# Will this change to a Trainium2 kernel pass its check?

The kernel runs 3 model parts in a row (whispe, codegen350, persimmon) on the 8 cores of one Trainium2 chip. It is written with Tile and Bass and kept as a source tree under src/, which a build step joins into one file. The check builds it, runs it in the instruction-level simulator with the race detector on, and compares the outputs with a reference. The source before the change passes.

## The change

~~~diff
--- a/src/common/arena.py
+++ b/src/common/arena.py
@@ -36,7 +36,7 @@
     ("swap", [128, 128], BF), ("s16", [128, 16], F32), ("s32", [128, 32], F32), ("half", [128, 1], F32),
     ("veca", [9, 256], BF), ("vecb", [24, 256], BF), ("cola", [128, 4, 9], F32), ("colb", [128, 4, 24], F32),
     ("bd12", [33, 1024], BF),
-    ("tableq", [128, 4, 256], BF),
+    ("vecq", [128, 256], BF), ("spread", [128, 128], BF), ("tableq", [128, 4, 256], BF),
     ("cos", [128, 512], BF), ("sin", [128, 512], BF), ("rcos", [128, 4, 16], BF), ("rsin", [128, 4, 16], BF),
     ("stat1", [128, 6, 2, 6], F32), ("mv1", [128, 6, 2], F32), ("rstd1", [128, 6], F32),
     ("qn", [128, 768], BF), ("kn", [128, 768], BF), ("qa", [128, 2, 768], BF), ("ka", [128, 2, 768], BF), ("v", [128, 6, 2, 65], BF),
--- a/src/common/consts.py
+++ b/src/common/consts.py
@@ -1,4 +1,4 @@
-from src.common.kit import ALU, AX, BF, F32, row
+from src.common.kit import ALU, AX, BF, F32, row, rows_of
 def units(K):
     nc, m = K.nc, K.mem
     nc.gpsimd.memset(m.ident[:], 1.0)
@@ -24,6 +24,10 @@
         eng.memset(t[64:128].rearrange("p h t -> p (h t)").bitcast(F32), 0.0)
     nc.gpsimd.memset(m.ka[64:65, :, :], 1.0)
     nc.gpsimd.memset(m.v[:, :, :, 64:65], 1.0)
+    for a in range(4):
+        rows = rows_of(a)
+        unit = m.ident[rows, 32 * a : 32 * a + 4][0:4].unsqueeze(2).broadcast_to([4, 4, 32])
+        nc.gpsimd.tensor_copy(out=m.spread[rows][0:4].rearrange("p (j t) -> p j t", j=4), in_=unit)
 def vectors(K):
     nc, m, ins = K.nc, K.mem, K.ins
     w = lambda n: ins["whispe_" + n]
@@ -33,6 +37,8 @@
     load(m.veca[8:9, 0:128], row(w("b_q")))
     load(m.veca[8:9, 128:256], row(w("b_k")))
     load(m.bv1[:], row(w("b_v")))
+    for a, n in enumerate(("whispe_g_m", "whispe_b_m", "codegen350_g_a", "codegen350_b_a")):
+        load(m.vecq[rows_of(a)][0:4], ins[n].rearrange("(j c) -> j c", j=4))
     at = 0
     for n in ("whispe_b_up", "codegen350_b_up", "persimmon_b_up", "persimmon_g_m", "persimmon_b_m"):
         src = ins[n].rearrange("(r c) -> r c", c=256)
--- a/src/common/sems.py
+++ b/src/common/sems.py
@@ -7,7 +7,7 @@
     dv cmb cmo vr pw hq tq hs
     up ge dn ea ev
     fo yq
-    col colv tab
+    col colv tab tp4 tq4
     rq sw t2 r1 rr vt vtt ve
     sq fa fu bc br be bs bu
     f3 y3
--- a/src/common/vectors.py
+++ b/src/common/vectors.py
@@ -1,10 +1,12 @@
-from src.common.kit import BF
-from src.common.stream import landed
-from src.whispe.config import load
-def quad_tables(K, norm):
-    for a in (2 * norm, 2 * norm + 1):
-        for j in range(4):
-            K.dve.wait_ge(*landed(K, load(f"q{a}{j}")))
+from src.common.kit import BF, rows_of
+def quad_tables(K):
+    S, m = K.sem, K.mem
+    K.pe.wait_ge(S.mx, 12)
+    for a in range(4):
+        K.pe.matmul(m.bank(a)[:, 0:256], lhsT=m.spread[rows_of(a)][0:4], rhs=m.vecq[rows_of(a)][0:4], start=True, stop=True).then_inc(S.tp4, 1)
+    for a in (0, 2):
+        K.act.wait_ge(S.tp4, a + 2)
+        K.act.copy(out=m.tableq[:, a : a + 2, :], in_=m.bank(a, 2).rearrange("p (a c) -> p a c", a=2)[:, :, 0:256]).then_inc(S.tq4, 1)
 def later_vectors(K):
     S, m = K.sem, K.mem
     out = m.bank(7).bitcast(BF)
--- a/src/schedule.py
+++ b/src/schedule.py
@@ -89,20 +89,22 @@
             if (b, k) == (2, 3):
                 oproj.project(K, 0)
         attention.values(K, A, b, b, 4)
+        if b == 2:
+            vectors.quad_tables(K)
         attention.values(K, A, b, b, 5)
         if b == 0:
             exchange.wait_hello(K)
         oproj.deal_mix(K, b)
 def whispe_ffn(K):
     quadnorm.combine(K, 0)
-    vectors.quad_tables(K, 0)
     oproj.finish(K, 0)
     oproj.turn(K, 1)
     quadnorm.turn(K, 0, 0)
     oproj.project(K, 1)
     quadnorm.combine(K, 1)
     oproj.finish(K, 1)
-    consts.warm(K, 34, 0)
+    K.pe.wait_ge(K.sem.tq4, 2)
+    consts.warm(K, 30, 0)
     for m in range(4):
         ffn1.up(K, 0, m)
         if m == 1:
@@ -132,7 +134,6 @@
         ffn1.up(K, 2, m)
         if m == 1:
             quadnorm.combine(K, 3)
-            vectors.quad_tables(K, 1)
             norm2.finish(K, 0)
             fuse.chunk(K, 3)
     quadnorm.turn(K, 3, 0)
@@ -276,7 +277,6 @@
     stream.stream(K, first.load("wo0"), loads1.loads(K))
     stream.stream(K, second.load("wq"), loads2.loads(K))
     stream.stream(K, third.load("wu0"), loads3.loads(K))
-    K.sp.wait_ge(K.sem.r_p[3][1], exchange.HERE)
     landed_rows(K, K.sp, (0, 1), K.sem.got0)
 def layers(K):
     S, m = K.sem, K.mem
--- a/src/whispe/config.py
+++ b/src/whispe/config.py
@@ -2,10 +2,7 @@
 NAME = "whispe_"
 BLOCKS, TILES, CHUNKS = 3, 6, 8
 HEADS = Attention(keys=768, causal=False, piece0={0: 0, 1: 6, 2: 12}, score_banks=(0, 2), mix_bank=6)
-LOADS = [
-    *"x0 x1 wq x2 x3 wk wv x4 x5 wo0 wo1 wo2 wo3 xq0 xq1 xq2 xq3 wu0 wu1 wd0 wd1".split(),
-    *(f"q{a}{j}" for a in range(4) for j in range(4)),
-]
+LOADS = "x0 x1 wq x2 x3 wk wv x4 x5 wo0 wo1 wo2 wo3 xq0 xq1 xq2 xq3 wu0 wu1 wd0 wd1".split()
 def load(name):
     return LOADS.index(name)
 
--- a/src/whispe/loads.py
+++ b/src/whispe/loads.py
@@ -1,5 +1,5 @@
 import concourse.bass as bass
-from src.common.kit import quarter, row, rows_of
+from src.common.kit import quarter, rows_of
 from src.common.stream import by_chunk, chunked
 def first_loads(K):
     m, w = K.mem, lambda n: K.ins["whispe_" + n]
@@ -10,13 +10,11 @@
     m, w = K.mem, lambda n: K.ins["whispe_" + n]
     pid = K.sp.partition_id()
     mine = w("x").rearrange("(b s t) n -> s t b n", b=3, s=8)[bass.ds(pid, 1)].rearrange("o t b n -> (o t) b n")
-    tables = [K.ins[n] for n in ("whispe_g_m", "whispe_b_m", "codegen350_g_a", "codegen350_b_a")]
     wo, wu, wd = w("w_o").rearrange("(s p) n -> p s n", s=8), by_chunk(w("w_up")), w("w_down").rearrange("(k p) n -> p k n", p=128)
     return [
         *[(m.wo1[:, s : s + 2], wo[:, s : s + 2]) for s in range(0, 8, 2)],
         *[(m.xq[rows_of(j)], mine[:, :, quarter(j)]) for j in range(4)],
         *[(chunked(m.wu1[:])[:, j : j + 2], wu[:, j : j + 2]) for j in (0, 2)],
         *[(m.wd1[:, k : k + 2], wd[:, k : k + 2]) for k in (0, 2)],
-        *[(m.tableq[rows_of(j), a], row(v, 256 * j, 256).broadcast_to([32, 256])) for a, v in enumerate(tables) for j in range(4)],
     ]
 
--- a/src/whispe/oproj.py
+++ b/src/whispe/oproj.py
@@ -44,5 +44,7 @@
     quadnorm.read(K, b, m.z[:, b, :])
 def finish(K, b):
     m = K.mem
+    if b == 0:
+        K.dve.wait_ge(K.sem.tq4, 2)
     quadnorm.finish(K, b, m.z[:, b, :], m.tableq[:, 0, :], m.tableq[:, 1, :])
 
~~~

## Review

Nothing has been printed yet beyond the change itself, which replaces sixteen table loads by four matmuls and two copies. Where does the arena place vecq, spread and tableq, and which tiles share their bytes?

~~~text
$ cat -n src/common/arena.py | sed -n '1,80p'
1	from math import prod
2	from concourse import mybir
3	from src.common.kit import BF, F32
4	BASE, TOP = 16512, 229344
5	def lay(at, *rows):
6	    plan = {}
7	    for name, shape, dtype in rows:
8	        plan[name] = (shape, dtype, at)
9	        at += (prod(shape[1:]) * (4 if dtype == F32 else 2) + 31) // 32 * 32
10	    return plan, at
11	A, END_A = lay(
12	    BASE,
13	    ("x", [128, 6, 1024], BF), ("h1", [128, 8, 768], BF),
14	    ("wq1", [128, 8, 128], BF), ("wk1", [128, 8, 128], BF), ("wv1", [128, 8, 128], BF),
15	    ("bv1", [1, 128], BF), ("bo1", [1, 1024], BF),
16	)
17	A2, _ = lay(BASE, ("tmp3", [128, 2, 1024], BF))
18	A3, END_A3 = lay(BASE, ("wd3", [128, 8, 2048], BF))
19	B, END_B = lay(END_A, ("wo1", [128, 8, 1024], BF), ("wu1", [128, 8, 512], BF), ("wd1", [128, 4, 1024], BF))
20	B2, END_B2 = lay(
21	    END_A,
22	    ("w3", [128, 8, 1024], BF),
23	    ("turn_q", [128, 2, 256], BF), ("turn_1", [128, 2, 256], F32), ("turn_2", [128, 2, 256], F32), ("turn_v", [128, 256], BF),
24	    ("relu3", [128, 4, 256], F32), ("bd3", [1, 2048], BF), ("brow", [128, 1024], BF),
25	)
26	C, END_C = lay(
27	    END_B,
28	    ("wq2", [128, 8, 128], BF), ("wk2", [128, 8, 128], BF), ("wv2", [128, 8, 128], BF),
29	    ("wo2", [128, 1024], BF), ("wu2", [128, 8, 512], BF), ("wd2", [128, 4, 1024], BF),
30	)
31	D, END_D = lay(END_C, ("wu3", [128, 16, 1024], BF))
32	E, END_E = lay(
33	    END_D,
34	    ("ident", [128, 128], BF), ("ones", [128, 128], BF), ("sel", [128, 2, 32], BF),
35	    ("quad", [128, 4, 32], F32), ("mask_qk", [128, 128], BF), ("mask_kq", [128, 128], BF),
36	    ("swap", [128, 128], BF), ("s16", [128, 16], F32), ("s32", [128, 32], F32), ("half", [128, 1], F32),
37	    ("veca", [9, 256], BF), ("vecb", [24, 256], BF), ("cola", [128, 4, 9], F32), ("colb", [128, 4, 24], F32),
38	    ("bd12", [33, 1024], BF),
39	    ("tableq", [128, 4, 256], BF),
40	    ("cos", [128, 512], BF), ("sin", [128, 512], BF), ("rcos", [128, 4, 16], BF), ("rsin", [128, 4, 16], BF),
41	    ("stat1", [128, 6, 2, 6], F32), ("mv1", [128, 6, 2], F32), ("rstd1", [128, 6], F32),
42	    ("qn", [128, 768], BF), ("kn", [128, 768], BF), ("qa", [128, 2, 768], BF), ("ka", [128, 2, 768], BF), ("v", [128, 6, 2, 65], BF),
43	    ("mcol", [128, 2, 4], BF), ("mpart", [128, 2, 2], BF), ("pT", [128, 4, 2, 256], BF), ("rsum", [128, 4], F32),
44	    ("mix", [128, 5, 2, 128], BF), ("mixT", [128, 2, 256], BF), ("mixg", [32, 3, 8, 128], BF), ("mixgT", [128, 2, 8, 32], BF), ("xq", [128, 3, 256], BF), ("z", [128, 3, 256], F32),
45	    ("stat", [128, 6, 6], F32), ("mv", [128, 6, 2], F32), ("var", [128, 6], F32), ("rstd", [128, 6], F32),
46	    ("cent", [128, 2, 256], F32), ("hq", [128, 2, 256], BF), ("hT", [128, 6, 256], BF),
47	    ("every", [128, 3, 8, 256], BF), ("hid", [128, 2, 4, 256], BF), ("part", [128, 2, 2, 1024], BF), ("pe", [128, 3, 2, 1024], BF),
48	    ("y", [128, 5, 256], BF), ("y3", [128, 4, 128], BF),
49	)
50	E1, _ = lay(E["mixg"][2], ("bcol", [128, 16, 32], BF), ("bup3", [128, 8], F32))
51	E0, _ = lay(E["pe"][2], ("wide", [128, 2, 4, 128], BF))
52	PRELUDE = ("s16", "s32", "veca")
53	assert A3["wd3"][2] + 6 * 4096 <= A["wq1"][2]
54	assert END_A3 <= END_A and END_B2 <= END_B and END_E <= TOP, (END_A3 - END_A, END_B2 - END_B, END_E - TOP)
55	class Arena:
56	    def __init__(self, nc, stack):
57	        stack.enter_context(nc.sbuf_tensor("arena", [128, TOP - BASE], mybir.dt.uint8))
58	        self.psum = stack.enter_context(nc.psum_tensor("banks", [128, 8 * 512], F32))
59	        self.placed = []
60	        for plan in (A, A2, A3, B, B2, C, D, E, E0, E1):
61	            for name, (shape, dtype, at) in plan.items():
62	                t = nc.alloc_sbuf_tensor_at(name, shape, dtype, offset=at)
63	                setattr(self, name, t)
64	                if name not in PRELUDE:
65	                    self.placed.append(t)
66	    def bank(self, i, n=1):
67	        return self.psum[:, 512 * i : 512 * (i + n)]
~~~

In E (rows 32 to 49 before the change), the diff gives vecq (512 bytes) and spread (256 bytes) own slots; only placed E0 and E1 overlap E, at pe and mixg, and line 54 limits END_E. What does the schedule issue around whispe_ffn, and who waits near the removed lines?

~~~text
$ cat -n src/schedule.py | sed -n '80,150p'
80	                attention.score_half(K, A, r, r, T)
81	            if (b, k) in ((0, 5), (1, 3)):
82	                if b == 0:
83	                    K.pe.wait_ge(K.sem.colv, 1)
84	                attention.maxima_row(K, A, b + 1, b + 1, bank=7)
85	            if (b, k) == (1, 5):
86	                tables.turn(K)
87	            if (b, k) == (2, 2):
88	                oproj.turn(K, 0)
89	            if (b, k) == (2, 3):
90	                oproj.project(K, 0)
91	        attention.values(K, A, b, b, 4)
92	        attention.values(K, A, b, b, 5)
93	        if b == 0:
94	            exchange.wait_hello(K)
95	        oproj.deal_mix(K, b)
96	def whispe_ffn(K):
97	    quadnorm.combine(K, 0)
98	    vectors.quad_tables(K, 0)
99	    oproj.finish(K, 0)
100	    oproj.turn(K, 1)
101	    quadnorm.turn(K, 0, 0)
102	    oproj.project(K, 1)
103	    quadnorm.combine(K, 1)
104	    oproj.finish(K, 1)
105	    consts.warm(K, 34, 0)
106	    for m in range(4):
107	        ffn1.up(K, 0, m)
108	        if m == 1:
109	            quadnorm.turn(K, 1, 1)
110	            oproj.turn(K, 2)
111	        if m == 2:
112	            oproj.project(K, 2)
113	    ffn1.down_first(K, 0)
114	    quadnorm.combine(K, 2)
115	    oproj.finish(K, 2)
116	    pieces1(K, 0)
117	    deal1(K, 0)
118	    for m in range(4):
119	        ffn1.up(K, 1, m)
120	        if m == 0:
121	            quadnorm.turn(K, 2, 2)
122	        if m % 2:
123	            fuse.chunk(K, m // 2)
124	    ffn1.down_first(K, 1)
125	    fuse.chunk(K, 2)
126	    pieces1(K, 1)
127	    deal1(K, 1)
128	    out1.add(K, 0)
129	    norm2.read(K, 0)
130	    fuse.columns(K)
131	    for m in range(4):
132	        ffn1.up(K, 2, m)
133	        if m == 1:
134	            quadnorm.combine(K, 3)
135	            vectors.quad_tables(K, 1)
136	            norm2.finish(K, 0)
137	            fuse.chunk(K, 3)
138	    quadnorm.turn(K, 3, 0)
139	    fuse.chunk(K, 4)
140	    ffn1.down_first(K, 2)
141	    out1.add(K, 1)
142	    norm2.read(K, 1)
143	    pieces1(K, 2)
144	    quadnorm.combine(K, 4)
145	    norm2.finish(K, 1)
146	def pieces1(K, b):
147	    for n, T in ffn1.PIECES:
148	        ffn1.down(K, b, n, T)
149	def deal1(K, b):
150	    for n in range(2):
~~~

Lines 91 and 92 show that quad_tables would run between values 4 and values 5 of batch 2, after oproj.project 0 at line 90. Which engine frees banks 0 to 3 in attention, and what does the mx count mean there?

~~~text
$ cat -n src/common/attention.py | sed -n '1,80p'
1	from dataclasses import dataclass
2	from src.common.kit import ACT, ALU, AX, BF, block, heads
3	SCALE = 0.125
4	@dataclass(frozen=True)
5	class Attention:
6	    keys: int
7	    causal: bool
8	    piece0: dict
9	    score_banks: tuple
10	    mix_bank: int
11	    def chunks(self, b):
12	        return min(2 * b + 2, self.keys // 128) if self.causal else self.keys // 128
13	    def first(self, b, k):
14	        return max(0, 128 * k - 256 * b) if self.causal else 0
15	def score_half(K, A, r, b, T, banks=None, after=None):
16	    S, m, banks = K.sem, K.mem, banks or A.score_banks
17	    q0 = 256 * b + 128 * T
18	    top = q0 + 128 if A.causal else A.keys
19	    out = [m.bank(banks[h], 2 if A.keys > 512 else 1) for h in range(2)]
20	    K.pe.wait_ge(S.mx, 4 * r + 2 * T if after is None else after)
21	    spans = [(k, min(top, k + 512)) for k in range(0, top, 512)]
22	    for k0, k1 in spans:
23	        for h in range(2):
24	            last = not A.causal and k1 == top
25	            ins = K.pe.matmul(out[h][:, k0:k1], lhsT=m.qn[heads(h), q0 : q0 + 128], rhs=m.kn[heads(h), k0:k1], start=True, stop=not A.causal or k1 < top)
26	            if last:
27	                ins.then_inc(S.sc, 1)
28	    if A.causal:
29	        for h in range(2):
30	            K.pe.matmul(out[h][:, q0:top], lhsT=m.ident[:], rhs=m.mask_qk[:], start=False, stop=True).then_inc(S.sc, 1)
31	    K.dve.wait_ge(S.sc, 4 * r + 2 * T - 2)
32	    width = 1024 if A.keys > 512 else 512
33	    step = (banks[1] - banks[0]) * 512 // width
34	    first = banks[0] * 512 // width
35	    both = m.psum[:].rearrange("q (x k) -> q x k", k=width)[:, first : first + step + 1 : step, 0:top]
36	    K.dve.tensor_reduce(out=m.mcol[:, r % 2, T::2], in_=both, axis=AX.X, op=ALU.max, negate=True).then_inc(S.mx, 2)
37	def maxima_row(K, A, r, b, bank=None):
38	    S, m, n = K.sem, K.mem, A.piece0[r]
39	    out = m.bank(4 + n % 2 if bank is None else bank).bitcast(BF)[64:65, 0:512]
40	    K.pe.wait_ge(S.mx, 4 * r + 4)
41	    if n >= 2 and bank is None:
42	        K.pe.wait_ge(S.ex, n - 1)
43	    for i in range(4):
44	        ins = K.pe.transpose(out[:, 128 * i : 128 * i + 128], m.mcol[:, r % 2, i : i + 1], m.ident[:])
45	    ins.then_inc(S.mr, 1)
46	    K.act.wait_ge(S.mr, r + 1)
47	    K.act.copy(out=m.qa[64:65, :, block(b)], in_=out.rearrange("o (h q) -> o h q", h=2)).then_inc(S.mq, 1)
48	def piece(K, A, r, b, k):
49	    S, m, n, f = K.sem, K.mem, A.piece0[r] + k, A.first(b, k)
50	    bank = m.bank(4 + n % 2)
51	    if k == 0:
52	        K.pe.wait_ge(S.mq, r + 1)
53	    if n >= 2:
54	        K.pe.wait_ge(S.ex, n - 1)
55	    diagonal = A.causal and 128 * k >= 256 * b
56	    K.pe.matmul(bank[:, 0:256], lhsT=m.ident[:], rhs=m.qn[:, 0:256], start=True, stop=True)
57	    for h in range(2):
58	        at = 256 * h + f
59	        ins = K.pe.matmul(bank[:, at : 256 * h + 256], lhsT=m.ka[:, h, 128 * k : 128 * k + 128], rhs=m.qa[:, h, 256 * b + f : 256 * b + 256], start=True, stop=not diagonal)
60	        if diagonal:
61	            ins = K.pe.matmul(bank[:, at : at + 128], lhsT=m.ident[:], rhs=m.mask_kq[:], start=False, stop=True)
62	    ins.then_inc(S.s2, 1)
63	    K.act.wait_ge(S.s2, n + 1)
64	    if n >= 4:
65	        K.act.wait_ge(S.av, n - 3)
66	    both = bank.rearrange("k (h q) -> k h q", h=2)
67	    K.act.activation(out=m.pT[:, n % 4, :, f:256], in_=both[:, :, f:256], func=ACT.Exp, scale=SCALE).then_inc(S.ex, 1)
68	def values(K, A, r, b, k):
69	    S, m, n = K.sem, K.mem, A.piece0[r] + k
70	    bank = m.bank(A.mix_bank)
71	    K.pe.wait_ge(S.ex, n + 1)
72	    if k == 0 and r:
73	        K.pe.wait_ge(S.mix, r)
74	        if r == 4:
75	            K.pe.wait_ge(S.mg, 4)
76	    for T in range(2):
77	        if A.causal and 128 * k >= 256 * b + 128 * (T + 1):
78	            continue
79	        for h in range(2):
80	            ins = K.pe.matmul(
~~~

The schedule does not show who increments mx, nor the other counters of this change. Which lines in src increment or wait on mx, r_p and got0?

~~~text
$ grep -rnE '(S|sem|K\.sem)\.(mx|tq4|tp4|got0|r_p|tab)\b|HERE' src
src/schedule.py:205:    K.pool.wait_ge(K.sem.r_p[3][1], exchange.HERE)
src/schedule.py:279:    K.sp.wait_ge(K.sem.r_p[3][1], exchange.HERE)
src/schedule.py:280:    landed_rows(K, K.sp, (0, 1), K.sem.got0)
src/schedule.py:284:    done = {(S.got0, 1): [K.y0[:, :]], (S.got0b, 1): [K.y0b[:, :]], (S.got1, 1): [K.y1[:, :]], **{(S.got2[n], 1): [K.y2[n][:, :]] for n in range(4)}, (S.fin, 2): [*(t[:] for t in m.placed), m.psum[:]]}
src/common/fold.py:1:from src.common.exchange import HERE, place_rows
src/common/fold.py:11:        K.pe.wait_ge(S.r_p[f][n], HERE)
src/common/quadnorm.py:1:from src.common.exchange import HERE, gather
src/common/quadnorm.py:53:    return K.sem.r_h[q], HERE
src/common/attention.py:20:    K.pe.wait_ge(S.mx, 4 * r + 2 * T if after is None else after)
src/common/attention.py:36:    K.dve.tensor_reduce(out=m.mcol[:, r % 2, T::2], in_=both, axis=AX.X, op=ALU.max, negate=True).then_inc(S.mx, 2)
src/common/attention.py:40:    K.pe.wait_ge(S.mx, 4 * r + 4)
src/common/exchange.py:2:HERE, SHARED, SENT = 16, 32, 16
src/common/exchange.py:6:    K.pool.wait_ge(K.sem.hello, HERE)
src/whispe/ffn.py:38:    ffn.deal(K, b, n, mem.pe[:, b, :, half], mem.part[:, b % 2, :, half], S.r_p[b][n], (S.sent_p0, S.sent_p1)[b % 2])
src/whispe/qkv.py:74:        K.dve.tensor_tensor(out=cols, in0=cols, in1=m.mpart[:], op=ALU.min).then_inc(S.mx, 4)
src/whispe/oproj.py:3:from src.common.exchange import HERE, deal_tokens
src/whispe/oproj.py:21:    K.pe.wait_ge(S.r_mix[b], HERE)
src/persimmon/loads.py:1:from src.common.exchange import HERE
src/persimmon/loads.py:19:        out[at] = (*out[at], (getattr(S, name), HERE))
src/persimmon/out.py:1:from src.common.exchange import HERE, SHARED, place_rows
src/persimmon/out.py:20:    K.pe.wait_ge(S.r_l[n], HERE)
src/codegen350/tables.py:22:    ins.then_inc(S.tab, 1)
src/codegen350/tables.py:23:    K.dve.wait_ge(S.tab, 1)
src/codegen350/ffn.py:53:    ffn.deal(K, i, n, mem.pe[:, b, :, half], mem.part[:, b, :, half], S.r_p[i][n], (S.sent_p0, S.sent_p1)[b])
~~~

Hazards now open: reuse of PSUM banks 0 to 3, the tq4 order for other readers of tableq, matmul base partition 96, prelude-to-critical ordering of vecq and spread, the semaphore budget, and the removed r_p wait. What do the loading and waiting functions in the rest of the schedule do, near the removed r_p wait?

~~~text
$ cat -n src/schedule.py | sed -n '225,304p'
225	def heads2(K, b):
226	    qkv2.project(K, b)
227	    qkv2.take(K, b)
228	    qkv2.rotate(K, b)
229	    qkv2.turn_values(K, b)
230	def pieces2(K, b):
231	    for n in range(2):
232	        for T in range(2):
233	            ffn2.down(K, b, n, T)
234	        ffn2.deal(K, b, n)
235	def persimmon(K):
236	    fuse.bias_rows(K)
237	    fuse.bias_sum(K)
238	    for m in range(8):
239	        ffn3.up(K, m)
240	        if m % 2:
241	            ffn3.relu(K, m - 1)
242	            ffn3.relu(K, m)
243	        if m == 2:
244	            out2.add(K, 0)
245	            out2.send(K, 0)
246	    landed_rows(K, K.pool, (2,), K.sem.got0b)
247	    landed_rows(K, K.pool, (3, 4), K.sem.got1)
248	    for n in range(4):
249	        for T in range(2):
250	            ffn3.down_first(K, n, T)
251	            if n and T:
252	                out3.add(K, n - 1)
253	                if n < 3:
254	                    out3.send(K, n - 1)
255	            if n >= 2 and T:
256	                out3.landed_on(K, K.dve, n - 2)
257	            ffn3.down(K, n, T)
258	    out3.send(K, 2)
259	    out3.add(K, 3)
260	    out3.send(K, 3)
261	def landed_rows(K, eng, folds, got):
262	    for f in folds:
263	        eng.wait_ge(K.sem.r_y[f], SHARED)
264	    eng.nop().then_inc(got, 1)
265	def finish(K):
266	    S = K.sem
267	    K.pool.wait_ge(S.sent, 23 * SENT)
268	    K.pool.wait_ge(S.sent_p0, 6 * SENT)
269	    K.pool.wait_ge(S.sent_p1, 4 * SENT)
270	    out3.landed_on(K, K.dve, 2)
271	    out3.landed_on(K, K.act, 3)
272	    K.pool.nop().then_inc(S.fin, 1)
273	    K.act.nop().then_inc(S.fin, 1)
274	def weights(K):
275	    stream.stream(K, 0, loads1.first_loads(K))
276	    stream.stream(K, first.load("wo0"), loads1.loads(K))
277	    stream.stream(K, second.load("wq"), loads2.loads(K))
278	    stream.stream(K, third.load("wu0"), loads3.loads(K))
279	    K.sp.wait_ge(K.sem.r_p[3][1], exchange.HERE)
280	    landed_rows(K, K.sp, (0, 1), K.sem.got0)
281	def layers(K):
282	    S, m = K.sem, K.mem
283	    prelude(K)
284	    done = {(S.got0, 1): [K.y0[:, :]], (S.got0b, 1): [K.y0b[:, :]], (S.got1, 1): [K.y1[:, :]], **{(S.got2[n], 1): [K.y2[n][:, :]] for n in range(4)}, (S.fin, 2): [*(t[:] for t in m.placed), m.psum[:]]}
285	    with K.tc.tile_critical(name="layers", done=done):
286	        weights(K)
287	        whispe_heads(K)
288	        whispe_rounds(K)
289	        whispe_ffn(K)
290	        codegen(K)
291	        persimmon(K)
292	        finish(K)
293	    K.sp.dma_start(out=K.outs[0][0:512, :], in_=K.y0[:, :])
294	    K.sp.dma_start(out=K.outs[0][512:768, :], in_=K.y0b[:, :])
295	    K.sp.dma_start(out=K.outs[1][:, :], in_=K.y1[:, :])
296	    for n in range(4):
297	        K.sp.dma_start(out=K.outs[2][:, 512 * n : 512 * n + 512], in_=K.y2[n][:, :])
~~~

Which banks and waits do the oproj functions use just after the new matmuls?

~~~text
$ cat -n src/whispe/oproj.py | sed -n '1,60p'
1	from src.common import quadnorm
2	from src.common.attention import mix
3	from src.common.exchange import HERE, deal_tokens
4	from src.common.kit import ALU, BF, quarter, rows_of
5	from src.common.stream import landed
6	from src.whispe.config import HEADS, load
7	def deal_mix(K, b):
8	    S, m = K.sem, K.mem
9	    mix(K, HEADS, b, b)
10	    K.pool.wait_ge(S.mix, b + 1)
11	    deal_tokens(K, m.mixg[:, b], m.mix[:, b], S.r_mix[b])
12	def turn(K, b):
13	    S, m = K.sem, K.mem
14	    out = quadnorm.chain_bank(K, b).bitcast(BF)[:, 640:896]
15	    if b == 0:
16	        K.pe.wait_ge(S.colv, 2)
17	    elif b == 1:
18	        K.pe.wait_ge(S.mix, 3)
19	    else:
20	        K.pe.wait_ge(S.hs, 1)
21	    K.pe.wait_ge(S.r_mix[b], HERE)
22	    for s in range(8):
23	        ins = K.pe.transpose(out[:, 32 * s : 32 * s + 32], m.mixg[:, b, s, :], m.ident[0:32, 0:32])
24	    ins.then_inc(S.mt, 1)
25	    K.dve.wait_ge(S.mt, b + 1)
26	    K.dve.tensor_copy(out=m.mixgT[:, b % 2], in_=out.rearrange("p (s t) -> p s t", s=8)).then_inc(S.mg, 1)
27	def project(K, b):
28	    S, m, out = K.sem, K.mem, quadnorm.chain_bank(K, b)[:, 0:256]
29	    if b == 0:
30	        for j in range(4):
31	            K.dve.wait_ge(*landed(K, load(f"xq{j}")))
32	    K.pe.wait_ge(S.mg, b + 1)
33	    for j in range(4):
34	        K.pe.matmul(out[rows_of(j)], lhsT=m.ones[0:1, 0:32], rhs=m.bo1[0:1, quarter(j)], start=True, stop=False)
35	    for s in range(8):
36	        if b == 0 and s % 2 == 0:
37	            K.pe.wait_ge(*landed(K, load(f"wo{s // 2}")))
38	        for j in range(4):
39	            ins = K.pe.matmul(out[rows_of(j)], lhsT=m.mixgT[:, b % 2, s, :], rhs=m.wo1[:, s, quarter(j)], start=False, stop=s == 7)
40	    ins.then_inc(S.zp, 1)
41	    K.dve.wait_ge(S.zp, b + 1)
42	    K.dve.tensor_tensor(out=m.z[:, b, :], in0=out, in1=m.xq[:, b, :], op=ALU.add).then_inc(S.zc, 1)
43	    K.dve.wait_ge(S.zc, b + 1)
44	    quadnorm.read(K, b, m.z[:, b, :])
45	def finish(K, b):
46	    m = K.mem
47	    quadnorm.finish(K, b, m.z[:, b, :], m.tableq[:, 0, :], m.tableq[:, 1, :])
~~~

The schedule shows quadnorm.combine and quadnorm.turn ahead of the PE wait on tq4. Which banks does quadnorm write, and which engines read the gain and bias tables?

~~~text
$ cat -n src/common/quadnorm.py | sed -n '1,70p'
1	from src.common.exchange import HERE, gather
2	from src.common.kit import ALU, BF, EPS
3	DV0 = 12
4	def chain_bank(K, q):
5	    return K.mem.bank(7 if q in (0, 2) else 6)
6	def read(K, q, src):
7	    S, st, mv = K.sem, K.mem.stat[:, q, :], K.mem.mv[:, q, :]
8	    K.dve.bn_stats(out=st, in_=src).then_inc(S.dv, 1)
9	    K.dve.wait_ge(S.dv, DV0 + 4 * q + 1)
10	    K.dve.bn_aggr(out=mv, in_=st).then_inc(S.dv, 1)
11	    K.dve.wait_ge(S.dv, DV0 + 4 * q + 2)
12	    K.dve.scalar_tensor_tensor(out=mv[:, 1:2], in0=mv[:, 0:1], scalar=mv[:, 0:1], in1=mv[:, 1:2], op0=ALU.mult, op1=ALU.add).then_inc(S.cmb, 1)
13	def combine(K, q):
14	    S, m = K.sem, K.mem
15	    K.pe.wait_ge(S.cmb, q + 1)
16	    K.pe.matmul(chain_bank(K, q)[:, 256:258], lhsT=m.quad[:].rearrange("k j t -> k (j t)"), rhs=m.mv[:, q, :], start=True, stop=True).then_inc(S.cmo, 1)
17	def finish(K, q, src, gain=None, bias=None):
18	    S, m = K.sem, K.mem
19	    mom = chain_bank(K, q)[:, 256:258]
20	    cent, out, var, rstd = m.cent[:, q % 2, :], m.hq[:, q % 2, :], m.var[:, q : q + 1], m.rstd[:, q : q + 1]
21	    K.dve.wait_ge(S.cmo, q + 1)
22	    K.dve.tensor_scalar(out=var, in0=mom[:, 0:1], scalar1=mom[:, 0:1], scalar2=mom[:, 1:2], op0=ALU.mult, op1=ALU.subtract).then_inc(S.dv, 1)
23	    K.dve.wait_ge(S.dv, DV0 + 4 * q + 3)
24	    K.dve.tensor_scalar(out=var, in0=var, scalar1=-1.0, scalar2=EPS, op0=ALU.mult, op1=ALU.add).then_inc(S.vr, 1)
25	    K.pool.wait_ge(S.vr, q + 1)
26	    K.pool.tensor_tensor(out=rstd, in0=var, in1=m.half[:], op=ALU.pow).then_inc(S.pw, 1)
27	    if gain is not None:
28	        K.dve.scalar_tensor_tensor(out=cent, in0=src, scalar=mom[:, 0:1], in1=gain, op0=ALU.subtract, op1=ALU.mult).then_inc(S.dv, 1)
29	        K.dve.wait_ge(S.dv, DV0 + 4 * q + 4)
30	    K.dve.wait_ge(S.pw, q + 1)
31	    if q >= 2:
32	        K.dve.wait_ge(S.tq, q - 1)
33	    if gain is not None:
34	        K.dve.scalar_tensor_tensor(out=out, in0=cent, scalar=rstd, in1=bias, op0=ALU.mult, op1=ALU.add).then_inc(S.hq, 1)
35	    else:
36	        K.dve.tensor_scalar(out=out, in0=src, scalar1=mom[:, 0:1], scalar2=rstd, op0=ALU.subtract, op1=ALU.mult).then_inc(S.hq, 1)
37	def turn(K, q, slot):
38	    S, m = K.sem, K.mem
39	    out = chain_bank(K, q).bitcast(BF)[:, 640:896]
40	    K.pe.wait_ge(S.hq, q + 1)
41	    for u in range(2):
42	        t = K.pe.transpose(out[:, 128 * u : 128 * u + 128], m.hq[:, q % 2, u:256:2], m.ident[:])
43	    t.then_inc(S.tq, 1)
44	    K.act.wait_ge(S.tq, q + 1)
45	    K.act.copy(out=m.hT[:, q, :], in_=out).then_inc(S.hs, 1)
46	    K.pool.wait_ge(S.hs, q + 1)
47	    gather(K, m.every[:, slot], m.hT[:, q, :], S.r_h[q])
48	def gathered(K, slot, c):
49	    j, u = divmod(c, 2)
50	    at = 32 * (4 * u + j)
51	    return K.mem.every[:, slot, :, at : at + 32]
52	def arrived(K, q):
53	    return K.sem.r_h[q], HERE
~~~

Quadnorm lines 27 to 36 read the gain and bias on DVE, chains staying in banks 6 and 7. Which lines in the codegen350 folder use banks, tableq or landed?

~~~text
$ grep -rnE 'bank\(|tableq|landed\(|LOADS|LOAD0|def load|index|\.ring' src/codegen350
src/codegen350/norm.py:7:    quadnorm.finish(K, 3 + b, m.y[:, b, :], m.tableq[:, 2, :], m.tableq[:, 3, :])
src/codegen350/config.py:2:from src.whispe.config import LOADS as BEFORE
src/codegen350/config.py:7:LOADS = "wq wk wv wo wu0 wu1 wu2 wu3 wd0 wd1 wd2 wd3".split()
src/codegen350/config.py:10:def load(name):
src/codegen350/config.py:11:    return len(BEFORE) + LOADS.index(name)
src/codegen350/tables.py:15:    out = m.bank(7).bitcast(BF)
src/codegen350/ffn.py:11:            K.pe.wait_ge(*landed(K, load(f"wu{j}")))
src/codegen350/ffn.py:21:    out = m.bank(HEADS.mix_bank).bitcast(BF)[:, 640:896]
src/codegen350/ffn.py:36:            K.pe.wait_ge(*landed(K, load(name)))
src/codegen350/loads.py:2:def loads(K):
src/codegen350/qkv.py:15:    outs = (m.bank(2)[:, 0:256], m.bank(2)[:, 256:512], m.bank(3)[:, 0:256])
src/codegen350/qkv.py:18:        K.pe.wait_ge(*landed(K, load(("wq", "wk", "wv")[x])))
src/codegen350/qkv.py:30:        K.act.copy(out=m.turn_q[:, x, :], in_=m.bank(2)[:, 256 * x : 256 * x + 256]).then_inc(S.rq, 1)
src/codegen350/qkv.py:32:    K.act.copy(out=m.turn_v[:], in_=m.bank(3)[:, 0:256]).then_inc(S.vt, 1)
src/codegen350/qkv.py:44:        K.pe.matmul(m.bank(4 + x)[:, 0:256], lhsT=m.swap[:], rhs=m.turn_q[:, x, :], start=True, stop=True).then_inc(S.sw, 1)
src/codegen350/qkv.py:48:        K.dve.tensor_tensor(out=m.turn_1[:, x, :], in0=m.bank(4 + x)[:, 0:256], in1=m.sin[:, block(b)], op=ALU.mult).then_inc(S.r1, 1)
src/codegen350/qkv.py:59:    out = m.bank(3).bitcast(BF)[:, 512:768]
~~~

The lines read so far do not show whether a matmul operand may start at partition 96. What do the documentation pages say on start partitions of matmul operands and of engine accesses?

~~~text
$ grep -rnE '[Pp]artition.*\b(32|64|96)\b|start partition|tile_position' docs
(library or docs, not printed)
~~~

The prelude stands outside the tile_critical of schedule line 285, and no printed line shows what orders vecq and spread with it. Where do the pages define tile_critical and its waits on earlier accesses?

~~~text
$ grep -rnE tile_critical docs
(library or docs, not printed)
~~~

The pages list 0, 32, 64 and 96 as the operand starts from which Bass derives the tile of a matmul, and codegen350/norm.py line 7 reads tables 2 and 3 through quadnorm.finish, so on DVE. The search pointed to docs/trainium-docs/programming-models/02-tile.md lines 118 to 140. What does a section with done wait for on entry?

~~~text
$ cat -n docs/trainium-docs/programming-models/02-tile.md | sed -n '78,157p'
(library or docs, not printed)
~~~

The page says a done section makes each instruction wait for earlier work on its tensors, so prelude loads of vecq should be covered. The mx 4 increment at qkv.py line 74 lacks its context. Which order do the qkv score and maxima steps give for batch 0?

~~~text
$ cat -n src/whispe/qkv.py | sed -n '10,80p'
10	    project_qk(K, b)
11	    project_v(K, b)
12	def project_qk(K, b):
13	    S, m, o = K.sem, K.mem, bank_qk(K, b)
14	    if b == 2:
15	        K.pe.wait_ge(S.qe, 3)
16	    for x, (w, name) in enumerate(((m.wq1, "wq"), (m.wk1, "wk"))):
17	        K.pe.wait_ge(*landed(K, load(name)))
18	        for c in range(8):
19	            if x == 0:
20	                wait_chunk(K, b, c)
21	            ins = K.pe.matmul(o[:, 256 * x : 256 * x + 256], lhsT=w[:, c, :], rhs=m.h1[:, c, block(b)], start=c == 0, stop=c == 7)
22	        ins.then_inc(S.q, 1)
23	def project_v(K, b):
24	    S, m = K.sem, K.mem
25	    K.pe.wait_ge(*landed(K, load("wv")))
26	    for T in range(2):
27	        out, at = bank_v(K, b)[:, 128 * T : 128 * T + 128], 256 * b + 128 * T
28	        K.pe.matmul(out, lhsT=m.ones[0:1, 0:128], rhs=m.bv1[:], start=True, stop=False)
29	        for c in range(8):
30	            ins = K.pe.matmul(out, lhsT=m.h1[:, c, at : at + 128], rhs=m.wv1[:, c, :], start=False, stop=c == 7)
31	    ins.then_inc(S.q, 1)
32	def keep(K, b, x):
33	    S, m = K.sem, K.mem
34	    K.act.wait_ge(S.q, 3 * b + max(x + 1, 2))
35	    if x == 2:
36	        K.act.copy(out=m.v[:, 2 * b : 2 * b + 2, :, 0:64], in_=bank_v(K, b).rearrange("p (T h c) -> p T h c", T=2, h=2)).then_inc(S.qe, 1)
37	        return
38	    dst, apart = ((m.qn, m.qa), (m.kn, m.ka))[x]
39	    bias = m.cola[:, 2 + x, 8:9]
40	    out = dst[:, block(b)]
41	    src = bank_qk(K, b)[:, 256 * x : 256 * x + 256]
42	    if x == 0:
43	        out, src = halves_first(out), src.rearrange("q (s T p) -> q s T p", s=8, T=2)
44	    K.act.activation(out=out, in_=src, func=ACT.Identity, bias=bias).then_inc(S.qe, 1)
45	    if b == 0:
46	        K.pool.wait_ge(S.pw1, 6)
47	    K.pool.wait_ge(S.qe, 3 * b + x + 1)
48	    for h in range(2):
49	        K.pool.tensor_copy(out=apart[0:64, h, block(b)], in_=dst[heads(h), block(b)]).then_inc(S.aug, 1)
50	FIRST_BANKS = ((2, 3), (5, 7))
51	def first_scores(K, part):
52	    S, m = K.sem, K.mem
53	    k0, k1 = ((0, 512), (512, 768))[part]
54	    K.pe.wait_ge(S.qe, (6, 8)[part])
55	    if part == 0:
56	        K.pe.wait_ge(S.hev, 16)
57	    for T in range(2):
58	        if part:
59	            K.pe.wait_ge(S.mp, T + 1)
60	        for h in range(2):
61	            ins = K.pe.matmul(
62	                m.bank(FIRST_BANKS[T][h])[:, 0 : k1 - k0], lhsT=m.qn[heads(h), 128 * T : 128 * T + 128], rhs=m.kn[heads(h), k0:k1], start=True, stop=True
63	            )
64	        ins.then_inc(S.sc0, 1)
65	    for T in range(2):
66	        K.dve.wait_ge(S.sc0, 2 * part + T + 1)
67	        a, b = FIRST_BANKS[T]
68	        both = m.psum[:].rearrange("q (x k) -> q x k", k=512)[:, a : b + 1 : b - a, 0 : k1 - k0]
69	        out = m.mcol[:, 0, T::2] if part else m.mpart[:, T]
70	        K.dve.tensor_reduce(out=out, in_=both, axis=AX.X, op=ALU.max, negate=True).then_inc(S.mp, 1)
71	    if part:
72	        K.dve.wait_ge(S.mp, 4)
73	        cols = m.mcol[:, 0, :].rearrange("q (h T) -> q T h", h=2)
74	        K.dve.tensor_tensor(out=cols, in0=cols, in1=m.mpart[:], op=ALU.min).then_inc(S.mx, 4)
~~~

Banks 0 to 3 columns 0 to 255 and both table uses resolve on the printed lines. Placement and the removed r_p wait were followed on printed lines too; whether the semaphores tp4 and tq4 fit stays open. Does the changed kernel pass the check?

## Verdict

1. The change replaces sixteen broadcast loads of tableq, guarded by landed waits on DVE, with four PE matmuls from vecq and spread and two ACT copies.
2. Memory: vecq (512 bytes) and spread (256) have own slots in E; summing the rows gives END_E 227360 + 768 = 228128, below TOP 229344.
3. Prelude: by 02-tile.md, under done each body instruction is held back until earlier work on its own tensors is through, which covers the loads and the spread copies.
4. Banks 0 to 3: mx reaches 12 as 4 (qkv.py 74) + 4 * 2 (attention.py 36), after the last whispe score reduction. The matmuls write columns 0 to 255, within what score_half wrote. Until the PE wait on tq4, values, oproj and quadnorm use banks 6 and 7; warm follows that wait.
5. Matmul order: ACT waits tp4 at 2 and 4 across four row tiles. qkv.py 60 to 64 already signals two row tiles with one increment, so in-order completion is likely accepted. Base partition 96 is among the starts that the pages list.
6. Readers: quadnorm.py 28 and 34 read tables on DVE, after its tq4 wait in oproj.finish 0, norm2 included.
7. Removed r_p wait: y0 stays guarded by r_y 0 and 1 before got0.
8. Open: the semaphore limit for two more names; a refusal is unlikely.

Forecast: passes.

## The check

~~~text
tile_stack_whispe_codegen350_persimmon.py: 33 modules, 1406 lines
Relative error of output 0 in the simulator: 3.332e-03
Relative error of output 1 in the simulator: 4.742e-03
Relative error of output 2 in the simulator: 5.692e-03
1 passed
~~~

## What the pass rests on

The check passed, with the largest printed relative error 5.692e-03 on output 2, so the semaphore budget sufficed. The DVE wait on tq4 in oproj.finish stands out, since quadnorm.py lines 28 and 34 read the tables on DVE. Does the race detector report the ACT copies against those reads once that wait is gone?

The DVE wait on tq4 at 2 in oproj.finish for b 0 orders the ACT copies into tableq before the DVE reads of gain and bias in quadnorm.finish. For b 0, the DVE waits on other engines that remain there, on cmo from PE and pw from the pool engine, follow the matmuls but not the ACT copies, and the PE wait on tq4 comes after combine 1. Without the DVE wait, the kernel should fail with a data race on tableq between an ACT write and a DVE read.

~~~diff
--- a/src/whispe/oproj.py
+++ b/src/whispe/oproj.py
@@ -44,7 +44,5 @@
     quadnorm.read(K, b, m.z[:, b, :])
 def finish(K, b):
     m = K.mem
-    if b == 0:
-        K.dve.wait_ge(K.sem.tq4, 2)
     quadnorm.finish(K, b, m.z[:, b, :], m.tableq[:, 0, :], m.tableq[:, 1, :])
 
~~~

The build likely succeeds and the simulator stops with a RaceCondition on tableq, between the ACT copy in vectors.py and the DVE scalar_tensor_tensor in quadnorm.py line 28 for batch 0.

~~~text
tile_stack_whispe_codegen350_persimmon.py: 33 modules, 1404 lines
E   concourse.bass_interp.WorkerRaceCondition: Worker process crashed during simulation: 1 (exit code 1), 2 (exit code 1), 3 (exit code 1), 4 (exit code 1), 5 (exit code 1), 6 (exit code 1), 7 (exit code 1), 8 (exit code 1)
E   Worker 1 raised bass_rust.RaceCondition: Single-core race (core 0)
E   READ(timed_kernel/tableq_138) without proper synchronization with prior op WRITE(timed_kernel/tableq_138) which is Activation instruction #70, but this READ is only synchronized with Activation instructions through #69.
E   Prior Instruction I-1178 : ACT TensorCopy wait:S[tp4]>=2 out=[dt.bfloat16@timed_kernel/tableq_138_set:[[1024, 128], [1, 512]]] in=[dt.float32@banks_set:[[4096, 128], [512, 2], [1, 256]]]  update:S[tq4]++1 layer=timed_kernel
E   Current Instruction I-1200 : DVE TensorScalarPtr out=[dt.float32@timed_kernel/cent_165_set:[[512, 128], [1, 256]]] in=[dt.float32@timed_kernel/z_160_set:[[768, 128], [1, 256]], dt.float32@banks_set+3840:[[4096, 128], [1, 1]], dt.bfloat16@timed_kernel/tableq_138_set:[[1024, 128], [1, 256]]] op0=AluOpType.subtract reverse0=False op1=AluOpType.mult reverse1=False apply_transpose=False is_tensor_scalar_addr=False is_scalar_tensor_tensor=True is_tensor_tensor_scan=False negate_second_output=False  update:S[dv]++1 layer=timed_kernel
E   Prior WRITE AP: PhysicalAccessPattern(ap=[[1024, 128], [1, 512]], offset=0, dtype=dt.bfloat16, dynamic_ap_info=None, memref='timed_kernel/tableq_138', memsetref='timed_kernel/tableq_138_set', shape_register=None, bass_ap=None)
E   Current READ AP: PhysicalAccessPattern(ap=[[1024, 128], [1, 256]], offset=0, dtype=dt.bfloat16, dynamic_ap_info=None, memref='timed_kernel/tableq_138', memsetref='timed_kernel/tableq_138_set', shape_register=None, bass_ap=None)
E   Shadow view of prior WRITE:700
E   Shadow view of current READ:732
E   Prior Instruction Traceback:
E     File "test_sim_stack_whispe_codegen350_persimmon.py", line 1161, in test_tile_stack_whispe_codegen350_persimmon
E       _rtest()
E     File "test_sim_stack_whispe_codegen350_persimmon.py", line 867, in test_tile_stack_whispe_codegen350_persimmon
E       _ret = tile_stack_whispe_codegen350_persimmon_kernel(tc, ins, outs)
E     File "src/main.py:24, in tile_stack_whispe_codegen350_persimmon_kernel
E       schedule__layers(K)
E     File "src/schedule.py:288, in schedule__layers
E       schedule__whispe_rounds(K)
E     File "src/schedule.py:93, in schedule__whispe_rounds
E       common_vectors__quad_tables(K)
E     File "src/common/vectors.py:9, in common_vectors__quad_tables
E       K.act.copy(out=m.tableq[:, a : a + 2, :], in_=m.bank(a, 2).rearrange("p (a c) -> p a c", a=2)[:, :, 0:256]).then_inc(S.tq4, 1)
E   Current Instruction Traceback:
E     File "test_sim_stack_whispe_codegen350_persimmon.py", line 1161, in test_tile_stack_whispe_codegen350_persimmon
E       _rtest()
E     File "test_sim_stack_whispe_codegen350_persimmon.py", line 867, in test_tile_stack_whispe_codegen350_persimmon
E       _ret = tile_stack_whispe_codegen350_persimmon_kernel(tc, ins, outs)
E     File "src/main.py:24, in tile_stack_whispe_codegen350_persimmon_kernel
E       schedule__layers(K)
E     File "src/schedule.py:289, in schedule__layers
E       schedule__whispe_ffn(K)
E     File "src/schedule.py:100, in schedule__whispe_ffn
E       whispe_oproj__finish(K, 0)
E     File "src/whispe/oproj.py:47, in whispe_oproj__finish
E       common_quadnorm__finish(K, b, m.z[:, b, :], m.tableq[:, 0, :], m.tableq[:, 1, :])
E     File "src/common/quadnorm.py:28, in common_quadnorm__finish
E       K.dve.scalar_tensor_tensor(out=cent, in0=src, scalar=mom[:, 0:1], in1=gain, op0=common_kit__ALU.subtract, op1=common_kit__ALU.mult).then_inc(S.dv, 1)
E   caused by RuntimeError: in instruction I-1200: OpDebugInfo(OpDebugInfoData { op_name: None, tensorizer_id: None, filename: Some("tile_stack_whispe_codegen350_persimmon.py"), lineno: Some(349), bass_funcname: Some("common_quadnorm__finish"), kernel_name: Some("test_tile_stack_whispe_codegen350_persimmon:timed_kernel"), 
E   (The other workers' errors are in this exception's `raised`, and on stderr.)
1 failed
~~~

## Why

In src/common/vectors.py, PE fills columns 0 to 255 of PSUM banks 0 to 3, and two ACT copies take them into tableq, each incrementing tq4. In src/whispe/oproj.py, finish for b 0 makes DVE wait for tq4 at 2 before quadnorm.finish reads the tables. With that wait the check passed; without it, worker 1 raised a RaceCondition between the ACT copy that waits for tp4 at 2 and the DVE read at quadnorm.py line 28. The runs do not isolate the second copy, the mx wait, the PE wait on tq4 or the removed r_p wait.

Here the check passed where DVE waited for the writes of tableq before reading it, on the landed loads before the change and on tq4 after it, and failed once the tq4 wait on DVE was removed.

Read before the verdict: src/common/arena.py:1-80, src/schedule.py:80-150, src/common/attention.py:1-80, src/schedule.py:225-304, src/whispe/oproj.py:1-60, src/common/quadnorm.py:1-70, docs/trainium-docs/programming-models/02-tile.md:78-157, src/whispe/qkv.py:10-80.
